# Will this change to a Trainium2 kernel pass its check?

The kernel runs 3 model parts in a row (switch, bloom560, glmedge) on the 8 cores of one Trainium2 chip. It is written with Tile and Bass and kept as a source tree under src/, which a build step joins into one file. The check builds it, runs it in the instruction-level simulator with the race detector on, and compares the outputs with a reference. The source before the change passes.

## The change

~~~diff
--- a/src/schedule.py
+++ b/src/schedule.py
@@ -80,8 +80,8 @@
     keep_warm(env, 2, "half")
     busiest.rounds()
     sw_project.add_own(env, t)
+    sw_route.load_most(env, t)
     keep_warm(env, 2, "low")
-    sw_route.load_most(env, t)
     env.w.open("sw.proj", env.note())
     sw_route.setup(env, t)
     sw_combine.first_tokens(env, t)
@@ -114,7 +114,7 @@
     bl_inputs.spread_bias(env, b)
     bl_qkv.clear_queries(env, b)
     bl_qkv.loads(env, b)
-    keep_warm(env, 12)
+    keep_warm(env, 15)
     env.enter("bl.qkv")
     first_turn, second_turn = bl_qkv.project(env, b)
     env.enter("bl.attn")
@@ -126,7 +126,7 @@
     bl_project.open_link(env, b, env.g)
     env.w.open("bl.proj", env.note())
     bl_project.add_residual(env, t, b)
-    keep_warm(env, 3, "wide")
+    keep_warm(env, 4, "wide")
     bl_project.project_out(env, b)
     env.enter("bl.hot")
     bl_project.add_bias(env, b)
~~~

## Review

The diff moves sw_route.load_most ahead of keep_warm(env, 2, "low") and raises two other keep_warm counts, all in src/schedule.py. In what order do the calls run up to the first hunk?

~~~text
$ cat -n src/schedule.py | sed -n '1,80p'
1	from src.bloom import attend as bl_attend
2	from src.bloom import inputs as bl_inputs
3	from src.bloom import mlp as bl_mlp
4	from src.bloom import norm as bl_norm
5	from src.bloom import output as bl_output
6	from src.bloom import project as bl_project
7	from src.bloom import qkv as bl_qkv
8	from src.bloom.plan import BL_SLOTS
9	from src.common.env import Env
10	from src.common.linear import keep_warm, spread
11	from src.common.plan import COMMON_SLOTS, attention_slots
12	from src.common.vectors import LATE
13	from src.glm import down as gl_down
14	from src.glm import hidden as gl_hidden
15	from src.glm import inputs as gl_inputs
16	from src.glm import output as gl_output
17	from src.glm import prep as gl_prep
18	from src.glm.plan import GL_SLOTS
19	from src.switch import attend as sw_attend
20	from src.switch import combine as sw_combine
21	from src.switch import inputs as sw_inputs
22	from src.switch import project as sw_project
23	from src.switch import qkv as sw_qkv
24	from src.switch import route as sw_route
25	from src.switch.config import BIAS_A, BIAS_B
26	from src.switch.plan import SW_SLOTS
27	ORDER = ["sw.norm", "sw.qkv", "sw.attn", "sw.proj", "sw.combine", "bl.norm", "bl.qkv", "bl.attn", "bl.proj", "bl.hot",
28	         "bl.cold", "gl.hidden", "gl.down", "bl.last", "gl.out"]
29	def run(tc, ins, outs):
30	    slots = COMMON_SLOTS + SW_SLOTS + BL_SLOTS + GL_SLOTS + attention_slots("sw") + attention_slots("bl")
31	    env = Env(tc, ins, outs, slots, ORDER, sw_inputs.SW_LOADS + bl_inputs.BL_LOADS + gl_inputs.GL_LOADS)
32	    with tc.manual_schedule():
33	        switch(env)
34	        bloom(env)
35	        glm(env)
36	    env.close()
37	def switch(env):
38	    t, b = env.t, env.b
39	    env.enter("sw.norm")
40	    env.find_core()
41	    sw_inputs.load_gain(env, t)
42	    sw_attend.open_swap(env, t)
43	    env.consts.first()
44	    sw_inputs.load_tokens(env, t)
45	    sw_inputs.load_weights(env, t, "qk")
46	    sw_inputs.load_gates(env, t)
47	    sent = sw_qkv.norm(env, t)
48	    sw_inputs.load_weights(env, t, "v", sent)
49	    sw_inputs.load_tables(env, t, sent)
50	    sw_qkv.gained_weights(env, t, "qk", env.nc.vector)
51	    busiest = sw_route.Busiest(env, t)
52	    busiest.masks()
53	    t["gm"] = env.sb("sw_gm")
54	    spread(env, t["gm"], t["gm_row"], ("act", "act"))
55	    sw_inputs.load_own(env, t, sw_qkv.first_half(env, t))
56	    late = env.vec.load(LATE, "v_late_rows")
57	    env.w.open("start")
58	    env.consts.rest()
59	    sw_attend.prepare(env, t)
60	    sw_qkv.gained_weights(env, t, "v", env.nc.gpsimd)
61	    sw_inputs.spread_table(env.nc.gpsimd, t["bias_b"], BIAS_B)
62	    env.consts.places()
63	    bl_inputs.clear_folded(env, b)
64	    bl_inputs.load_norm(env, b)
65	    env.enter("sw.qkv")
66	    q, q_b, q_a = sw_qkv.second_half(env, t, lambda: sw_inputs.spread_table(env.nc.vector, t["bias_a"], BIAS_A))
67	    bl_inputs.load_slope(env, b)
68	    env.w.small_loads()
69	    env.consts.orders()
70	    sw_inputs.share_wo(env, t)
71	    env.enter("sw.attn")
72	    t["v"] = env.sb("sw_v")
73	    v = sw_qkv.values(env, t)
74	    sw_attend.attend(env, t, [lambda: (q(), v[0]()), lambda: (q_b(), v[1]()), lambda: (q_a(), v[2]())], busiest.by_core)
75	    sw_attend.swap(env, t)
76	    env.enter("sw.proj")
77	    sw_inputs.share_b(env, t)
78	    keep_warm(env, 2, "low")
79	    busiest.packed()
80	    keep_warm(env, 2, "half")
~~~

Lines 37-80 show Switch up to keep_warm(env, 2, "half") at line 80, after sw_attend.swap at line 75; the lines that the diff changes lie further down. Where is keep_warm defined, and which other calls of it and of load_most does src/ hold?

~~~text
$ grep -rnE 'keep_warm|load_most|"warm|warm_' src
src/bloom/norm.py:3:from src.common.linear import evacuate, keep_warm
src/bloom/norm.py:32:    keep_warm(env, 6, "wide")
src/bloom/project.py:6:from src.common.linear import keep_warm
src/bloom/project.py:32:    keep_warm(env, 6, "wide")
src/bloom/project.py:34:    keep_warm(env, 2, "wide")
src/switch/route.py:37:def load_most(env, t):
src/switch/qkv.py:3:from src.common.linear import accumulate, evacuate, keep_warm
src/switch/qkv.py:23:    keep_warm(env, 12, "half")
src/switch/qkv.py:31:    keep_warm(env, 2, "half")
src/switch/qkv.py:37:    keep_warm(env, 6, "half")
src/schedule.py:10:from src.common.linear import keep_warm, spread
src/schedule.py:78:    keep_warm(env, 2, "low")
src/schedule.py:80:    keep_warm(env, 2, "half")
src/schedule.py:83:    keep_warm(env, 2, "low")
src/schedule.py:84:    sw_route.load_most(env, t)
src/schedule.py:89:    env.w.open("experts", keep_warm(env, 8))
src/schedule.py:93:    keep_warm(env, 8)
src/schedule.py:117:    keep_warm(env, 12)
src/schedule.py:129:    keep_warm(env, 3, "wide")
src/common/linear.py:7:def keep_warm(env, turns, bank="mid"):
~~~

The first lines of src/schedule.py ended at line 80, before the call that the diff moves. What follows load_most in Switch, and what surrounds the keep_warm calls in Bloom?

~~~text
$ cat -n src/schedule.py | sed -n '80,150p'
80	    keep_warm(env, 2, "half")
81	    busiest.rounds()
82	    sw_project.add_own(env, t)
83	    keep_warm(env, 2, "low")
84	    sw_route.load_most(env, t)
85	    env.w.open("sw.proj", env.note())
86	    sw_route.setup(env, t)
87	    sw_combine.first_tokens(env, t)
88	    sw_route.packers(env, t)
89	    env.w.open("experts", keep_warm(env, 8))
90	    bl_inputs.load_folded(env, b)
91	    bl_inputs.load_wo(env, b)
92	    env.w.open("experts, late")
93	    keep_warm(env, 8)
94	    sw_project.scale(env, t)
95	    sw_combine.scale_gates(env, t)
96	    bl_inputs.load_rows(env, b)
97	    sw_combine.more_rounds(env, t)
98	    sw_combine.experts(env, t, lambda: (sw_project.split(env, t), bl_inputs.alibi(env, b)))
99	    env.enter("sw.combine")
100	    bl_qkv.open_share(env, b)
101	    env.w.open("gather", env.note())
102	    sw_combine.turn_gates(env, t)
103	    env.vec.turn(LATE, late, "v_late")
104	    row = b["first_stats"] = bl_norm.FirstStats(env)
105	    sw_combine.output(env, t, row)
106	def bloom(env):
107	    t, b = env.t, env.b
108	    row = b["first_stats"]
109	    env.enter("bl.norm")
110	    bl_norm.first_norm(env, t, b, row)
111	    bl_qkv.share(env, b)
112	    bl_inputs.fold_bias(env, b)
113	    bl_inputs.fold_weights(env, b)
114	    bl_inputs.spread_bias(env, b)
115	    bl_qkv.clear_queries(env, b)
116	    bl_qkv.loads(env, b)
117	    keep_warm(env, 12)
118	    env.enter("bl.qkv")
119	    first_turn, second_turn = bl_qkv.project(env, b)
120	    env.enter("bl.attn")
121	    bl_attend.open_swap(env, t, b)
122	    bl_output.clear(env, b, env.g)
123	    bl_attend.attend(env, b, [first_turn, lambda: bl_attend.also(env, b, lambda link: sw_combine.home(env, t, link), second_turn())])
124	    bl_attend.swap(env, b)
125	    env.enter("bl.proj")
126	    bl_project.open_link(env, b, env.g)
127	    env.w.open("bl.proj", env.note())
128	    bl_project.add_residual(env, t, b)
129	    keep_warm(env, 3, "wide")
130	    bl_project.project_out(env, b)
131	    env.enter("bl.hot")
132	    bl_project.add_bias(env, b)
133	    bl_mlp.odd_tokens(env, b)
134	    env.enter("bl.cold")
135	    b["sums"] = bl_mlp.even_tokens(env, b)
136	def glm(env):
137	    b, g = env.b, env.g
138	    env.enter("gl.hidden")
139	    gl_prep.turn(env, g, 1)
140	    b["sums"].use()
141	    b["link"].run(bl_mlp.swap(b, False, bl_mlp.COLS[0]), bl_output.odd_home(env, b))
142	    sw_combine.store(env, env.t)
143	    gl_prep.scales(env, g)
144	    ends = bl_mlp.Sums(env, b, False, bl_mlp.ENDS[0])
145	    gl_hidden.hidden(env, g, lambda: ends.more(4))
146	    bl_output.even_half(env, b)
147	    env.enter("gl.down")
148	    marks = []
149	    gl_down.down(env, g, lambda h: marks.append(gl_output.spread(env, b, g, h)), lambda: ends.more(4))
150	    bl_output.store_odd(env, b)
~~~

Lines 83-85, from before the change, show keep_warm "low", then load_most, then env.w.open("sw.proj", env.note()); the diff puts load_most ahead of that keep_warm; grep places load_most at src/switch/route.py:37. Which engine or queue does load_most use, what does it read, and who writes that?

~~~text
$ cat -n src/switch/route.py | sed -n '1,80p'
1	from src.common.kinds import ALU, AX, BF16, F32, P, bcast
2	from src.switch.config import EXPERTS, SLOTS, SPARE, STACK
3	import concourse.bass as bass
4	FAR = 4096.0
5	DEEP = SLOTS // STACK
6	class Busiest:
7	    def __init__(self, env, t):
8	        self.env, self.nc, self.t = env, env.nc, t
9	        for n in ("mask", "each", "most", "by_core", "rounds", "mown", "pos", "over", "upto", "place"):
10	            t[n] = env.sb("sw_" + n)
11	    def masks(self):
12	        nc, t = self.nc, self.t
13	        nc.vector.tensor_scalar(out=t["mask"][:], in0=t["gates"][:], scalar1=0.0, scalar2=None, op0=ALU.not_equal)
14	        with nc.allow_low_precision("counts up to 8"):
15	            nc.vector.reduce_sum(out=t["each"][:], in_=t["mask"][:].rearrange("p n e -> p e n"), axis=AX.X)
16	        nc.vector.tensor_scalar(out=t["mown"][:], in0=t["gown"][:], scalar1=0.0, scalar2=None, op0=ALU.not_equal)
17	        nc.vector.tensor_scalar(out=t["pos"][:], in0=t["mown"][:], scalar1=-FAR, scalar2=FAR, op0=ALU.mult, op1=ALU.add)
18	    def by_core(self):
19	        nc, t, ps = self.nc, self.t, self.env.ps("mid", [P, 2, EXPERTS], F32)
20	        nc.tensor.matmul(ps[:, 0, :], lhsT=self.env.consts.block[:], rhs=t["each"][:], start=True, stop=True)
21	        nc.tensor.matmul(ps[:, 1, :], lhsT=self.env.consts.before[:], rhs=t["mown"][:], start=True, stop=True)
22	        nc.vector.tensor_scalar(out=t["over"][:], in0=ps[:, 0, :], scalar1=-float(DEEP), scalar2=0.0, op0=ALU.add, op1=ALU.max)
23	        nc.vector.tensor_scalar(out=t["over"][:], in0=t["over"][:], scalar1=float(DEEP), scalar2=None, op0=ALU.min)
24	        nc.vector.reduce_max(out=t["most"][:, 0:1], in_=ps[:, 0, :], axis=AX.X)
25	        nc.vector.tensor_tensor(out=t["pos"][:], in0=t["pos"][:], in1=ps[:, 1, :], op=ALU.add)
26	    def packed(self):
27	        nc, t, ps = self.nc, self.t, self.env.ps("mid", [P, EXPERTS], F32)
28	        nc.tensor.matmul(ps[:], lhsT=self.env.consts.earlier[:], rhs=t["over"][:], start=True, stop=True)
29	        nc.vector.tensor_tensor(out=t["upto"][:], in0=ps[:], in1=t["over"][:], op=ALU.add)
30	        nc.vector.reduce_max(out=t["most"][:, 1:2], in_=t["upto"][:], axis=AX.X)
31	        nc.vector.tensor_tensor(out=t["by_core"][:, 0:1], in0=t["most"][:, 0:1], in1=t["most"][:, 1:2], op=ALU.max)
32	    def rounds(self):
33	        nc, t, row = self.nc, self.t, self.env.ps("mid", [P, P], F32)
34	        nc.tensor.matmul(row[0:1, :], lhsT=t["by_core"][:, 0:1], rhs=self.env.consts.ident[:], start=True, stop=True)
35	        nc.vector.reduce_max(out=t["most"][0:1, 1:2], in_=row[0:1, :], axis=AX.X)
36	        nc.vector.tensor_copy(out=t["rounds"][0:1, :], in_=t["most"][0:1, 1:2])
37	def load_most(env, t):
38	    t["most_here"] = env.nc.values_load(t["rounds"][0:1, 0:1], min_val=0, max_val=P)
39	def packers(env, t):
40	    nc, place, e = env.nc, t["place"], bass.ds(env.pid, 1)
41	    for n in ("pack", "unpack", "gone"):
42	        t[n] = env.sb("sw_" + n)
43	    raw, slot = env.sb("sw_slot_raw"), env.sb("sw_slot")
44	    nc.vector.tensor_scalar(out=raw[:], in0=env.consts.place[:], scalar1=DEEP - 1, scalar2=None, op0=ALU.bitwise_and)
45	    nc.vector.tensor_copy(out=slot[:], in_=raw[:])
46	    nc.vector.tensor_tensor(out=t["gone"][:], in0=t["over"][:, e], in1=slot[:], op=ALU.is_le)
47	    nc.vector.tensor_tensor(out=place[:], in0=t["upto"][:, e], in1=t["over"][:, e], op=ALU.subtract)
48	    nc.vector.tensor_tensor(out=place[:], in0=place[:], in1=slot[:], op=ALU.add)
49	    nc.vector.scalar_tensor_tensor(out=place[:], in0=t["gone"][:], scalar=FAR, in1=place[:], op0=ALU.mult, op1=ALU.add)
50	    count = env.consts.count[:, 0:SPARE].unsqueeze(1).broadcast_to([P, P // SPARE, SPARE])
51	    nc.vector.tensor_scalar(out=t["pack"][:].rearrange("p (g c) -> p g c", c=SPARE), in0=count, scalar1=place[:], scalar2=None,
52	                            op0=ALU.is_equal)
53	    turned = env.ps("low", [P, P], BF16)
54	    nc.tensor.transpose(turned[:], t["pack"][:], env.consts.ident[:])
55	    nc.scalar.copy(out=t["unpack"][:], in_=turned[:])
56	def pickers(env, t):
57	    nc = env.nc
58	    pick, gpick = (t[n][:].rearrange("p j (e c) -> p e j c", e=EXPERTS) for n in ("pick", "gpick"))
59	    shape = [P, EXPERTS, STACK, DEEP]
60	    count = env.consts.count[:, 0:SLOTS].rearrange("p (j c) -> p j c", j=STACK).unsqueeze(1).broadcast_to(shape)
61	    nc.vector.tensor_tensor(out=pick, in0=count, in1=t["pos"][:].unsqueeze(2).unsqueeze(3).broadcast_to(shape), op=ALU.is_equal)
62	    nc.vector.tensor_tensor(out=gpick, in0=pick, in1=t["gown"][:].unsqueeze(2).unsqueeze(3).broadcast_to(shape), op=ALU.mult)
63	def turn_pickers(env, gpick, slot):
64	    turned = env.sb(slot)
65	    flipped = env.ps("low", [P, STACK, P], BF16)
66	    for j in range(STACK):
67	        env.nc.tensor.transpose(flipped[:, j, :], gpick[:, j, :], env.consts.ident[:])
68	    env.nc.vector.tensor_copy(out=turned[:], in_=flipped[:])
69	    return turned
70	def setup(env, t):
71	    for n in ("pick", "gpick"):
72	        t[n] = env.sb("sw_" + n)
73	    pickers(env, t)
74	def left_out(env, t):
75	    nc, had, ps = env.nc, env.sb("sw_had"), env.ps("low", [P, EXPERTS], F32)
76	    nc.vector.tensor_tensor(out=had[:], in0=t["upto"][:], in1=t["over"][:], op=ALU.subtract)
77	    nc.vector.tensor_scalar(out=had[:], in0=had[:], scalar1=-1.0, scalar2=float(SPARE), op0=ALU.mult, op1=ALU.add)
78	    nc.vector.tensor_scalar(out=had[:], in0=had[:], scalar1=0.0, scalar2=None, op0=ALU.max)
79	    nc.vector.tensor_tensor(out=had[:], in0=had[:], in1=t["over"][:], op=ALU.min)
80	    nc.vector.tensor_scalar(out=had[:], in0=had[:], scalar1=float(DEEP), scalar2=None, op0=ALU.add)
~~~

The grep placed the definition of keep_warm at src/common/linear.py:7 and listed its calls with banks "low", "half", "wide" and the default "mid". Which engine runs it, what does it read, and which PSUM tile does each bank name write?

~~~text
$ cat -n src/common/linear.py | sed -n '1,50p'
1	from src.common.kinds import ACT, ALU, F32, P
2	def accumulate(env, out, pairs, start=True, stop=True):
3	    pairs = list(pairs)
4	    mms = [env.nc.tensor.matmul(out, lhsT=lhsT, rhs=rhs, start=start and i == 0, stop=stop and i == len(pairs) - 1)
5	           for i, (lhsT, rhs) in enumerate(pairs)]
6	    return mms[0], mms[-1]
7	def keep_warm(env, turns, bank="mid"):
8	    ps = env.ps(bank, [P, 512], F32)
9	    for _ in range(turns):
10	        last = env.nc.tensor.matmul(ps[:], lhsT=env.consts.ident[:], rhs=env.consts.warm[:], start=True, stop=True)
11	    return last
12	def pieces(env, widths, product, each):
13	    at = 0
14	    for n, width in enumerate(widths):
15	        part = slice(at, at + width)
16	        ps = env.ps("low" if n % 2 else "mid", [P, width], F32)
17	        product(ps, part)
18	        each(ps, part)
19	        at += width
20	def spread(env, out, row, engines):
21	    width = row.shape[-1] // len(engines)
22	    for n, on in enumerate(engines):
23	        part = slice(n * width, (n + 1) * width)
24	        ps = env.ps("low", [P, width], F32)
25	        accumulate(env, ps[:], [(env.consts.ones[0:1, :], row[:, part])])
26	        evacuate(env, out[:, part], ps[:], on)
27	def evacuate(env, out, in_, on, scale=None, bias=None):
28	    nc = env.nc
29	    if on == "act":
30	        if scale is None and bias is None:
31	            return nc.scalar.copy(out=out, in_=in_)
32	        if bias is None:
33	            return nc.scalar.mul(out=out, in_=in_, mul=scale)
34	        return nc.scalar.activation(out=out, in_=in_, func=ACT.Identity, bias=bias, scale=1.0 if scale is None else scale)
35	    if scale is None and bias is None:
36	        return nc.vector.tensor_copy(out=out, in_=in_)
37	    if bias is None:
38	        return nc.vector.tensor_scalar(out=out, in0=in_, scalar1=scale, scalar2=None, op0=ALU.mult)
39	    if scale is None:
40	        return nc.vector.tensor_scalar(out=out, in0=in_, scalar1=bias, scalar2=None, op0=ALU.add)
41	    return nc.vector.tensor_scalar(out=out, in0=in_, scalar1=scale, scalar2=bias, op0=ALU.mult, op1=ALU.add)
~~~

In linear.py lines 7-11 keep_warm issues nc.tensor matmuls from consts.ident and consts.warm into one PSUM tile; route.py 32-38 has VectorE write rounds and values_load read it without an engines argument. Hazards: a blocked engine order around values_load, the PSUM slots, and counts tied to env.note. How do src/common/env.py's ps and note work?

~~~text
$ cat -n src/common/env.py | sed -n '1,80p'
1	from contextlib import ExitStack
2	from concourse import mybir
3	from src.common.arena import Arena
4	from src.common.consts import Consts
5	from src.common.stream import Stream
6	from src.common.vectors import Vectors
7	class Env:
8	    def __init__(self, tc, ins, outs, slots, order, loads):
9	        self.tc, self.nc, self.ins, self.outs = tc, tc.nc, ins, outs
10	        self.stack, self.pipe_sems, self.pipe_set = ExitStack(), {}, 0
11	        self.arena = Arena(self, slots, order)
12	        self.w = Stream(self, loads)
13	        self.vec = Vectors(self)
14	        self.consts = Consts(self)
15	        self.t, self.b, self.g = {}, {}, {}
16	    def find_core(self):
17	        self.pid = self.nc.partition_id(engines=[mybir.EngineType.Pool, mybir.EngineType.DVE, mybir.EngineType.SP,
18	                                                  mybir.EngineType.PE, mybir.EngineType.Activation])
19	        self.half = self.pid & 1
20	    def enter(self, stage):
21	        self.arena.enter(stage)
22	    def pipe_sem(self, key):
23	        if key not in self.pipe_sems:
24	            self.pipe_sems[key] = self.tc.alloc_semaphore("_".join(str(x) for x in key))
25	        return self.pipe_sems[key]
26	    def next_pipe_set(self):
27	        self.pipe_set = 1 - self.pipe_set
28	        return self.pipe_set
29	    def arrived(self, tile):
30	        note, one = self.sb("c_note"), tile[tuple(slice(0, 1) for _ in tile.shape)]
31	        return self.nc.gpsimd.tensor_copy(out=note[0:1, :], in_=one.rearrange(" ".join("abcde"[:len(one.shape)]) + " -> a (" + " ".join("bcde"[:len(one.shape) - 1]) + ")"))
32	    def note(self):
33	        note = self.sb("c_note")
34	        return self.nc.gpsimd.memset(note[:], 0.0)
35	    def sb(self, name):
36	        return self.arena.sbuf(name)
37	    def ps(self, name, shape, dtype):
38	        return self.arena.psum(name, shape, dtype)
39	    def close(self):
40	        self.stack.close()
~~~

The route.py lines left open which engines values_load occupies, as it names no engines there. Where does lib/ define values_load?

~~~text
$ grep -rnE 'def values_load|def value_load|def load_reg|values_load\(' lib/concourse
(library or docs, not printed)
~~~

The diff's first hunk stands after sw_attend.swap (line 75 of src/schedule.py) and moves a register load that may hold engines. Does src/switch/attend.py place an engine instruction or wait that the moved load could now stand ahead of?

~~~text
$ cat -n src/switch/attend.py | sed -n '1,60p'
1	import concourse.bass as bass
2	from src.common.attention import Group, Pipeline, Step, Unit
3	from src.common.exchange import RING, Link
4	from src.common.kinds import P
5	from src.common.linear import evacuate
6	def open_swap(env, t):
7	    t["mix_in"], t["ht"], t["wo"] = env.sb("sw_mix_in"), *([env.sb(f"sw_{name}{n}") for n in range(2)] for name in ("ht", "wo"))
8	    t["swap"] = Link(env, [t["mix_in"][:], *(tile[:, :, :, :] for tile in (*t["ht"], t["wo"][1]))], RING)
9	def prepare(env, t):
10	    t["mix_t"] = env.sb("sw_mix_t")
11	    t["q"], t["qb"] = [env.sb(f"sw_q{n}") for n in range(2)], env.sb("sw_qb")
12	    for n in range(2):
13	        env.nc.gpsimd.memset(t["q"][n][64:128, :], 0.0)
14	    env.nc.gpsimd.memset(t["qb"][0:64, :], 0.0)
15	    env.nc.gpsimd.memset(t["mix_t"][64:128, :, :], 0.0)
16	ORDER = [(0, i) for i in range(3)] + [(1, i) for i in range(4)] + [(0, i) for i in range(3, 8)]
17	def attend(env, t, extra, late):
18	    nc = env.nc
19	    mix_t = t["mix_t"]
20	    def flip(head, i):
21	        part, at = slice(head * 64, head * 64 + 64), 0 if i == 7 else i % 4
22	        def end(bank, mix, first, last):
23	            nc.tensor.matmul(bank[part, at, :], lhsT=mix[:, 0:64], rhs=env.consts.mirror[:], start=first, stop=last,
24	                             skip_group_check=True)
25	        return end
26	    def head_a(first, last, on):
27	        def end(bank):
28	            evacuate(env, mix_t[0:64, first:last + 1, :], bank[0:64, :, :], on)
29	        return end
30	    def head_b(bank):
31	        nc.scalar.copy(out=mix_t[64:128, bass.ds(env.half * 4, 4), :], in_=bank[64:128, :, :])
32	        t["marks"] = [send(env, t, 1)]
33	    def unit(head, i):
34	        part, place = slice(head * 64, head * 64 + 64), slice(i % 4 * P, (i % 4 + 1) * P)
35	        q, bias, first = ((t["q"][i // 4], t["bias_a"], 896), (t["qb"], t["bias_b"], 384))[head]
36	        return Unit(q[:, place], lambda n, w: t["k"][n][:, 0:w], lambda j: t["v"][:, j, part],
37	                    bias[:, first - P * i:first - P * i + 1024], 1024, copy={6: "dve", 7: "apart"}.get(i, "turns"),
38	                    idle={6: 4, 7: 10}.get(i, 0))
39	    groups = [Group({"A": (4, [head_a(0, 3, "act")]), "B": (4, [head_b])}), Group({"A": (3, [head_a(4, 6, "act")])}, "wide"),
40	              Group({"A": (1, [head_a(7, 7, "dve")])})]
41	    steps = [Step([unit(head, i)], flip(head, i), groups[(i >= 4) + (i == 7)], "AB"[head], "wide" if i == 7 else "low")
42	             for head, i in ORDER]
43	    Pipeline(env, "sw", steps).run(extra, 12, [
44	        ("values", 9), ("copy", 10, "dve"), ("invert", 10), ("scale", 9),
45	        ("flip", 11), ("copy", 11, "act"), ("finish", 7), ("invert", 11), ("copy", 11, "dve"), ("values", 10), ("scale", 10),
46	        ("end", 8), ("end", 9), late, ("values", 11), ("scale", 11), ("end", 10), ("finish", 10), ("end", 11), ("finish", 11)])
47	def send(env, t, head):
48	    part = slice(head * 64, head * 64 + 64)
49	    return t["swap"].broadcast(t["mix_in"][part, :, :], t["mix_t"][part, :, :], "rearrange", "R p S t -> S p R t")
50	def swap(env, t):
51	    for mark in (*t["marks"], send(env, t, 0)):
52	        mark()
53	    t["swap"].close()
~~~

env.py 32-34 makes note a GpSimd memset of c_note; in attend.py 30-32 ScalarE copies the second head with the registered half and a call of send follows, and swap (50-53) calls the marks. The grep pointed to lib/concourse/bass.py lines 1904 and 1939. Which engines does values_load occupy?

~~~text
$ cat -n lib/concourse/bass.py | sed -n '1900,1979p'
(library or docs, not printed)
~~~

src/schedule.py line 82 puts sw_project.add_own between the rounds and the moved load, and line 94 puts sw_project.scale after them. Which engine and PSUM bank does add_own in src/switch/project.py use, and what does it read?

~~~text
$ cat -n src/switch/project.py | sed -n '1,60p'
1	import concourse.bass as bass
2	from src.common.kinds import ALU, F32, P
3	from src.common.norms import sum_squares
4	from src.switch.config import D, EPS
5	HALF, THIRD = D // 2, D // 3
6	def add_own(env, t):
7	    t["proj_ps"] = [env.ps(bank, [P, THIRD], F32) for bank in ("mid", "low", "mid")]
8	    for n, ps in enumerate(t["proj_ps"]):
9	        env.nc.tensor.matmul(ps[:], lhsT=env.consts.ident[:], rhs=t["own"][:, n * THIRD:(n + 1) * THIRD], start=True, stop=False)
10	def project_out(env, t, pick):
11	    t["x2"], t["h2"] = env.sb("sw_x2"), env.sb("sw_h2")
12	    parts = [slice(n * THIRD, (n + 1) * THIRD) for n in range(3)]
13	    def used(n):
14	        pick(n, parts[n])
15	        env.nc.scalar.copy(out=t["x2"][:, parts[n]], in_=t["proj_ps"][n][:])
16	    for n, (ps, part) in enumerate(zip(t["proj_ps"], parts)):
17	        for who, wo in enumerate(t["wo"]):
18	            first = 4 - env.half * 4 if who else env.half * 4
19	            for h in range(2):
20	                for i in range(2):
21	                    mix = t["mix_in"][:, bass.ds(first + 2 * i + h, 1), :].rearrange("p c t -> p (c t)")
22	                    env.nc.tensor.matmul(ps[:], lhsT=mix, rhs=wo[:, h, i, part], start=False, stop=who == h == i == 1)
23	        env.nc.vector.tensor_tensor(out=t["h2"][:, part], in0=ps[:], in1=t["gm"][:, part], op=ALU.mult)
24	        if n:
25	            used(n - 1)
26	    used(2)
27	def scale(env, t):
28	    nc, sums = env.nc, env.sb("sw_sums")
29	    for n in range(2):
30	        sum_squares(env, sums[:, n:n + 1], t["x2"][:, n * HALF:(n + 1) * HALF], env.sb("sw_sq2")[:])
31	    s2 = t["s2"] = env.sb("sw_ss2")
32	    nc.vector.tensor_tensor(out=s2[:], in0=sums[:, 0:1], in1=sums[:, 1:2], op=ALU.add)
33	    nc.vector.tensor_scalar(out=s2[:], in0=s2[:], scalar1=1.0 / D, scalar2=EPS, op0=ALU.mult, op1=ALU.add)
34	    nc.vector.reciprocal(out=s2[:], in_=s2[:])
35	def split(env, t):
36	    nc = env.nc
37	    t["x2_parts"] = [env.sb(f"sw_x2_{n}") for n in ("high", "low")]
38	    nc.gpsimd.tensor_copy(out=t["x2_parts"][0][:], in_=t["x2"][:])
39	    nc.gpsimd.tensor_tensor(out=t["x2_parts"][1][:], in0=t["x2"][:], in1=t["x2_parts"][0][:], op=ALU.subtract)
~~~

env.py lines 35-38 hand env.ps and env.sb to the Arena imported from src/common/arena.py. Does arena.psum give each name its own bank?

~~~text
$ cat -n src/common/arena.py | sed -n '1,80p'
1	from dataclasses import dataclass
2	from math import prod
3	from concourse import mybir
4	from src.common.kinds import BF16, F32, P
5	SBUF_BYTES = 212_863 // 32 * 32
6	SIZE = {"bf16": 2, "f32": 4, "i32": 4}
7	BANKS = {"wide": (0, 2, 2), "half": (2, 1, 2), "mid": (4, 1, 2), "low": (6, 1, 2), "lows": (6, 2, 1)}
8	BANK_BYTES = 2048
9	@dataclass
10	class Slot:
11	    name: str
12	    shape: tuple
13	    first: str
14	    last: str
15	    dtype: str = "bf16"
16	    bufs: int = 1
17	    parts: int = P
18	    @property
19	    def bytes(self):
20	        return -(-prod(self.shape) * SIZE[self.dtype] // 32) * 32
21	def place(slots, order):
22	    at = {stage: i for i, stage in enumerate(order)}
23	    spans = {s.name: (at[s.first], at[s.last]) for s in slots}
24	    assert len(spans) == len(slots), "two slots have one name"
25	    placed, offsets = [], {}
26	    for s in sorted(slots, key=lambda s: (spans[s.name][0] - spans[s.name][1], -s.bytes * s.bufs)):
27	        a, b = spans[s.name]
28	        taken = sorted((o, o + n) for o, n, c, d in placed if c <= b and a <= d)
29	        off = 0
30	        for lo, hi in taken:
31	            if off + s.bytes * s.bufs <= lo:
32	                break
33	            off = max(off, hi)
34	        assert off + s.bytes * s.bufs <= SBUF_BYTES, f"{s.name}: {off} + {s.bytes * s.bufs} bytes do not fit"
35	        placed.append((off, s.bytes * s.bufs, a, b))
36	        offsets[s.name] = off
37	    return offsets
38	class Arena:
39	    def __init__(self, env, slots, order):
40	        self.slots = {s.name: s for s in slots}
41	        self.offsets = place(slots, order)
42	        self.types = {"bf16": BF16, "f32": F32, "i32": mybir.dt.int32}
43	        self.pool = env.stack.enter_context(env.tc.tile_pool(name="arena", bufs=1))
44	        self.banks = env.stack.enter_context(env.tc.psum_pool(name="banks", bufs=1))
45	        self.order, self.now, self.count = list(order), 0, 0
46	    def enter(self, stage):
47	        self.now += 1
48	        assert self.order[self.now - 1] == stage, f"stage {stage} is out of order"
49	    def sbuf(self, name):
50	        s = self.slots[name]
51	        now = self.order[self.now - 1]
52	        live = self.order[self.order.index(s.first):self.order.index(s.last) + 1]
53	        assert now in live, f"{name} lives in {live}, not in {now}"
54	        self.count += 1
55	        return self.pool.tile(
56	            [s.parts, *s.shape], self.types[s.dtype], name=f"{name}_{self.count}", tag=name, bufs=s.bufs,
57	            offset=self.offsets[name])
58	    def psum(self, name, shape, dtype):
59	        first, banks, bufs = BANKS[name]
60	        self.count += 1
61	        assert prod(shape[1:]) * (4 if dtype == F32 else 2) <= banks * BANK_BYTES
62	        return self.banks.tile(
63	            shape, dtype, name=f"{name}_{self.count}", tag=name, bufs=bufs, offset=first * BANK_BYTES,
64	            padded_shape=[P, banks * BANK_BYTES // (4 if dtype == F32 else 2)] if len(shape) == 2 else None)
~~~

bass.py 1942 sets all engines by default; add_own opens mid, low, mid; arena.py line 7 gives mid and low two buffers each, and load_most takes none. No release rule was shown. attend.py line 3 imports Link from src/common/exchange.py: do its waits count anything that the moved load or the added matmuls increment?

~~~text
$ cat -n src/common/exchange.py | sed -n '1,80p'
1	from concourse.bass import Dst, RemoteDMATransfer, Src
2	from src.common.kinds import GROUPS
3	from src.common.routes import ARMS, CROSSING, ENGINE_PAIRS, FAN_ENGINES, arms, engines_between, rank_of, reach
4	RING = 17
5	class Link:
6	    def __init__(self, env, buffers, count=1, stream=None, tied=True, own=False):
7	        self.env = env
8	        self.guard = env.tc.collective(replica_groups=GROUPS, shared_outs=buffers, sems=count + own, stream=stream,
9	                                       alternate_barrier_sems=not tied)
10	        self.cc = self.guard.__enter__()
11	        self.sems = list(self.cc.sems)
12	        self.own, self.sent = self.sems.pop() if own else None, [0] * ARMS
13	    def close(self):
14	        self.guard.__exit__(None, None, None)
15	    def take(self, count=1):
16	        taken, self.sems = self.sems[:count], self.sems[count:]
17	        assert len(taken) == count, "open the link with more semaphores"
18	        return taken
19	    def broadcast(self, dst, src, kind, pattern):
20	        (sem,) = self.take()
21	        count = self.cc.remote_dma_broadcast_einops(dst, src, remote_sem=sem, local_sem=self.own, **{kind: pattern})
22	        if self.own:
23	            self.sent = [n + self.env.nc.gpsimd.remote_dma_broadcast_local_sem_inc for n in self.sent]
24	        return lambda: self.cc.wait_inc(sem, count, acquire=[dst])
25	    def run(self, *steps):
26	        for arm in arms(self.env):
27	            for send, _ in steps:
28	                send(arm)
29	        for _, mark in steps:
30	            mark()
31	    def send(self, arm, dst, src, sem, rank):
32	        core, mask = reach(arm, rank)
33	        self.cc.remote_dma(dst, src, remote_sem=sem, pid=core.pnc, routing_id=core.rid, dma_engine_mask=mask,
34	                           local_sem=self.own)
35	        self.sent[arm.logical] += mask.bit_count()
36	    def to_peer(self, dst, src, whole=None):
37	        (sem,) = self.take()
38	        def send(arm):
39	            to, of = (x(rank_of(arm)) if callable(x) else x for x in (dst, src))
40	            self.send(arm, to, of, sem, rank_of(arm) ^ 1)
41	        return send, lambda: self.cc.wait_inc(sem, 16, acquire=[dst if whole is None else whole])
42	    def to_die(self, piece, whole):
43	        (sem,) = self.take()
44	        def send(arm):
45	            for d in (2, 3, 1):
46	                self.send(arm, *piece(d), sem, rank_of(arm) ^ d)
47	        return send, lambda: self.cc.wait_inc(sem, 3 * 16, acquire=whole)
48	    def to_all(self, dst, src, senders):
49	        (sem,) = self.take()
50	        rows = src.shape[0]
51	        def send(arm):
52	            if rank_of(arm) in senders:
53	                first = senders.index(rank_of(arm)) * rows
54	                self.cc.remote_dma_fused(fan_out(arm, sem, dst[first:first + rows], src), local_sem=self.own)
55	                self.sent[arm.logical] += 16
56	        return send, lambda: self.cc.wait_inc(sem, len(senders) * FAN_ENGINES, acquire=[dst])
57	    def to_root(self, every, pieces):
58	        (sem,) = self.take()
59	        def send(arm):
60	            for slot, mine in pieces:
61	                self.send(arm, slot(rank_of(arm)), mine, sem, 0)
62	            if not rank_of(arm):
63	                self.cc.wait_inc(sem, len(pieces) * sum(engines_between(r, 0) for r in range(8)), acquire=[every])
64	        return send, lambda: None
65	    def settle(self, sources):
66	        def wait(arm):
67	            self.cc.wait_inc(self.own, self.sent[arm.logical], acquire_for_writing=sources, block_collective=True)
68	            self.sent[arm.logical] = 0
69	        return wait, lambda: None
70	def root_stores(env, stores):
71	    for arm in arms(env):
72	        if not rank_of(arm):
73	            for out, src in stores:
74	                env.nc.gpsimd.dma_start(out=out, in_=src)
75	def fan_out(arm, recv, slot, src):
76	    near, far = ([pair for pair in ENGINE_PAIRS if bool(pair & CROSSING) == crosses] for crosses in (False, True))
77	    sends = []
78	    for to in range(8):
79	        core, _ = reach(arm, to)
80	        mask = (near if to // 4 == rank_of(arm) // 4 else far).pop()
~~~

exchange.py counts transfers on link semaphores (24, 41, 67) and names neither the moved load nor keep_warm; the engine of wait_inc was not shown. The library's generated waits and bounds check remain unread. Does the changed kernel pass on 8 cores?

## Verdict

1. The change moves load_most ahead of two TensorE matmuls and raises keep_warm from 12 to 15 and from 3 to 4.
2. Block. route.py 32-38: TensorE writes the row, VectorE writes rounds, values_load reads it with all engines by default (bass.py 1942). These producers (schedule.py 81) precede the load in both versions. Between old and new place stand the keep_warm matmuls alone (linear.py 9-10), on TensorE; they write nothing that rounds needs. No cycle follows from these lines.
3. PSUM. load_most takes no tile, so the order of env.ps requests stays. arena.py 7 gives low two buffers. add_own (project.py 7) takes one low tile after line 78's; line 83 takes the next, the buffer of line 78's warm tile if turns alternate (likely), not the open accumulation. keep_warm takes one tile before its loop, so 15 and 4 turns rewrite that same tile, with no new request.
4. Swap. In attend.py 30-32 ScalarE copies with env.half and a call of send follows; the marks at 50-53 run at schedule.py 75, before the moved load, as before. exchange.py 24, 41 and 67 wait for transfer counts, which the matmuls do not appear in.
5. Note. line 85's GpSimd memset (env.py 34) still follows the load.
6. Open: Tile's generated semaphores and the bounds check's form were not read. This weighs most, yet likely comes out harmless, as producers and tiles are unchanged.

Forecast: passes.

## The check

~~~text
tile_stack_switch_bloom560_glmedge.py: 43 modules, 2031 lines
Relative error of output 0 in the simulator: 4.018e-03
Relative error of output 1 in the simulator: 6.735e-03
Relative error of output 2 in the simulator: 7.660e-03
1 passed
~~~

## What the pass rests on

The check passed with errors up to 7.660e-03; its output did not show the library's generated waits. route.py 36 and 38 make VectorE's write of rounds before the load the order that the moved call depends on. Who else in src/ uses rounds and the loaded most_here, so that a patch removes that order alone?

~~~text
$ grep -rnE '"rounds"|sw_rounds|most_here|busiest\.|"sw_" \+ n' src
src/switch/inputs.py:43:    t["gates"], t["gown"], t["gm_row"] = (env.sb("sw_" + n) for n in ("gates", "gown", "gm_row"))
src/switch/route.py:9:        for n in ("mask", "each", "most", "by_core", "rounds", "mown", "pos", "over", "upto", "place"):
src/switch/route.py:10:            t[n] = env.sb("sw_" + n)
src/switch/route.py:36:        nc.vector.tensor_copy(out=t["rounds"][0:1, :], in_=t["most"][0:1, 1:2])
src/switch/route.py:38:    t["most_here"] = env.nc.values_load(t["rounds"][0:1, 0:1], min_val=0, max_val=P)
src/switch/route.py:42:        t[n] = env.sb("sw_" + n)
src/switch/route.py:72:        t[n] = env.sb("sw_" + n)
src/switch/plan.py:39:    Slot("sw_rounds", (1,), "sw.norm", "sw.combine", "i32"),
src/switch/combine.py:24:    with env.tc.If(t["most_here"] > SLOTS):
src/schedule.py:52:    busiest.masks()
src/schedule.py:74:    sw_attend.attend(env, t, [lambda: (q(), v[0]()), lambda: (q_b(), v[1]()), lambda: (q_a(), v[2]())], busiest.by_core)
src/schedule.py:79:    busiest.packed()
src/schedule.py:81:    busiest.rounds()
~~~

The earlier reads left open what a load from a tile nobody has written does. Which lines of lib/ speak of reads of unwritten tiles or of uninitialized memory, at the build or in the simulator?

~~~text
$ grep -rnE 'uninitialized|never written|unwritten|read before (it|any)' lib/concourse
(library or docs, not printed)
~~~

The grep over src/ shows route.py 36 as the one writer line of rounds and route.py 38 as its one reader; bass_interp_rust.pyi 453-465 holds a read check, on by default, for unwritten or foreign bytes. Does the changed kernel still pass once load_most stands ahead of the write?

The moved load_most is safe because busiest.rounds(), which has VectorE write t["rounds"] at route.py 36, still precedes the all-engine values_load of route.py 38. With load_most ahead of busiest.rounds(), the load has no earlier writer to wait for, and the write would instead follow the load. The engines should then load SBUF bytes that no instruction wrote through this tensor, so the read check, or Tile at the build, should reject the kernel.

~~~diff
--- a/src/schedule.py
+++ b/src/schedule.py
@@ -78,9 +78,9 @@
     keep_warm(env, 2, "low")
     busiest.packed()
     keep_warm(env, 2, "half")
+    sw_route.load_most(env, t)
     busiest.rounds()
     sw_project.add_own(env, t)
-    sw_route.load_most(env, t)
     keep_warm(env, 2, "low")
     env.w.open("sw.proj", env.note())
     sw_route.setup(env, t)
~~~

Bad read: the build likely succeeds, and the simulator should stop at the register load of sw_rounds with an uninitialized or potentially conflicting read of SBUF.

~~~text
tile_stack_switch_bloom560_glmedge.py: 43 modules, 2031 lines
E   concourse.bass_interp.WorkerFailure: Worker process crashed during simulation: 1 (exit code 1), 2 (exit code 1), 3 (exit code 1), 4 (exit code 1), 5 (exit code 1), 6 (exit code 1), 7 (exit code 1), 8 (exit code 1)
E   Worker 1 raised RuntimeError: Attempt to read data for sbuf tensor sw_rounds_47_774 (id: 45) accessed memory that's uninitialized [len(self.mem_ids) = 412]
E   caused by RuntimeError: in instruction I-1749: OpDebugInfo(OpDebugInfoData { op_name: None, tensorizer_id: None, filename: Some("tile_stack_switch_bloom560_glmedge.py"), lineno: Some(1619), bass_funcname: Some("switch_route__load_most"), kernel_name: Some("test_tile_stack_switch_bloom560_glmedge:timed_kernel"), 
E   (The other workers' errors are in this exception's `raised`, and on stderr.)
1 failed
~~~

## Why

In src/switch/route.py, line 36 has VectorE write t["rounds"], and line 38 loads that value. The change moves sw_route.load_most only past the keep_warm(env, 2, "low") of line 83 in src/schedule.py, whose matmuls write a PSUM tile, so busiest.rounds() at line 81 still comes first. The changed kernel passed. With load_most moved ahead of busiest.rounds() and add_own, all eight workers crashed, and worker 1 reported an uninitialized read of sw_rounds in load_most. That run bears out that the load rests on the earlier write. No run tests the two raised keep_warm counts apart from the move.

In these runs, load_most after busiest.rounds() held, with the keep_warm of line 83 before or after it, and load_most before busiest.rounds() failed.

Read before the verdict: src/schedule.py:1-80, src/schedule.py:80-150, src/switch/route.py:1-80, src/common/linear.py:1-50, src/common/env.py:1-80, src/switch/attend.py:1-60, lib/concourse/bass.py:1900-1979, src/switch/project.py:1-60, src/common/arena.py:1-80, src/common/exchange.py:1-80.
